# Will this change to a Trainium2 kernel pass its check?

The kernel runs 3 model parts in a row (pe, gru, lumina) on the 8 cores of one Trainium2 chip. It is written with Tile and Bass and kept as a source tree under src/, which a build step joins into one file. The check builds it, runs it in the instruction-level simulator with the race detector on, and compares the outputs with a reference. The source before the change passes.

## The change

~~~diff
--- a/src/pe/attention.py
+++ b/src/pe/attention.py
@@ -4,7 +4,7 @@
 PIECES = ((0, 512), (512, 768))
 BANKS_MAX, BANKS_SCORE, BANKS_OUT, BANKS_EARLY = banks.of("max")[::2], banks.of("score"), banks.of("out"), banks.of("tile")
 JOBS = [(j, h) for j in range(len(CHUNKS)) for h in range(2)]
-LEAD = 1
+SPARE = 9
 EARLY = 2
 LATER = (1, 3)
 class State:
@@ -12,11 +12,14 @@
         self.max_ring, self.score_ring = softmax.Pass(BANKS_MAX), softmax.Pass(BANKS_SCORE)
         self.early_ring = softmax.Pass(BANKS_EARLY)
         self.rows, self.scored, self.weighed, self.inverse, self.divided = {}, {}, {}, {}, {}
-        self.first, self.maxes = [], []
+        self.first, self.maxes, row = [], [], None
         for i, job in enumerate(JOBS):
             first, second, finish = max_units(k, self, job, self.early_ring if i < EARLY else self.max_ring)
-            (self.first if i < EARLY else self.maxes).extend(first)
-            self.maxes += [*second, finish]
+            self.first += first if i < EARLY else []
+            units = second if i < EARLY else first + second
+            self.maxes += [units[0], *([row] if row else []), *units[1:]]
+            row = finish
+        self.maxes.append(row)
     def early(self, k, count):
         for _ in range(count):
             self.first.pop(0)()
@@ -25,14 +28,15 @@
     j, h = job
     _, _, t0, n, _, _ = CHUNKS[j]
     tiles = n // P
+    m, marks = sb.pe_m1[:, h, 0:tiles], []
     def unit(t, i):
         k0, width = PIECES[i]
         softmax.max_unit(k, (ring, s.max_ring)[i], sb.pe_qa[:, h, t0 + t * P : t0 + (t + 1) * P], sb.pe_ka[:, h], k0, width, sb.pe_m2[:, h, t, i : i + 1])
+        if (t, i) == (tiles - 1, 1):
+            k.dve.after(*s.max_ring.read[s.max_ring.count - 1])
+            marks.append(k.dve.mark(nc.vector.reduce_max(out=m, in_=sb.pe_m2[:, h, 0:tiles], axis=AXIS.X)))
     def finish():
-        m = sb.pe_m1[:, h, 0:tiles]
-        k.dve.after(*s.max_ring.read[s.max_ring.count - 1])
-        mark = k.dve.mark(nc.vector.reduce_max(out=m, in_=sb.pe_m2[:, h, 0:tiles], axis=AXIS.X))
-        s.rows[job] = softmax.max_rows(k, m, mark, tiles, s.max_ring, sb.pe_qa[64:65, h, t0 : t0 + n], k.dve)
+        s.rows[job] = softmax.max_rows(k, m, marks[0], tiles, s.max_ring, sb.pe_qa[64:65, h, t0 : t0 + n], k.dve)
     return [lambda t=t: unit(t, 0) for t in range(tiles)], [lambda t=t: unit(t, 1) for t in range(tiles)], finish
 def units_of(job):
     tiles = 512 // CHUNKS[job[0]][3]
@@ -92,16 +96,17 @@
     for call in p.beside:
         maxes.pop(0)()
         call()
-    for _ in range(LEAD):
-        maxes.pop(0)()
+    beside = len(maxes)
     for i in range(len(units) + 2 + LATER[-1]):
         if i < len(units):
             score(k, s, *units[i])
-        if maxes:
+        if i in p.late:
+            p.late[i]()
+        while maxes and len(maxes) > beside - (i + 1) * beside / (len(units) - SPARE):
             maxes.pop(0)()
         if 2 <= i < len(units) + 2:
             job, t, tiles = units[i - 2]
-            k.pe.after(k.dve, p.values[min((t + tiles - 1) // 4, 2)])
+            k.pe.after(k.dve, p.values[2])
             value(k, s, job, t, tiles)
             if t + tiles == TILES:
                 later[i + LATER[0]] = lambda job=job: invert(k, s, job)
--- a/src/pe/first.py
+++ b/src/pe/first.py
@@ -125,16 +125,19 @@
     s.early(k, 1)
     f.value_product(1, 0, 1)
     s.early(k, 2)
+    f.value_product(1, 2, 3)
+    f.values(1)
     p = f.p
     k.norms, p.tables = f.n, f.tables[2]
-    def last():
-        k.pe.after(k.act, k.act.n)
-        f.angled(2, 0)
-        f.summed(2, 0, bank=project.BANK_SPARE)
-        f.values(1)
+    def value_product():
         f.value_product(2, 0, 1)
         p.last = f.marks[2]
-        f.values(2)
-    p.beside = (lambda: None, lambda: f.value_product(1, 2, 3), lambda: None, lambda: None, last)
+    def queries():
+        f.angled(2, 0)
+        k.pe.after(k.pool, k.cols)
+        f.summed(2, 0, bank=project.BANK_SPARE)
+    none = lambda: None
+    p.beside = (none, none, none, value_product, none, lambda: f.values(2))
+    p.late = {0: queries}
     return p, s
 
~~~

## Review

The diff's first file, src/pe/attention.py, moves reduce_max into unit() and changes the order of the max units; what do max_units, score, value and invert look like before the change?

~~~text
$ cat -n src/pe/attention.py | sed -n '1,80p'
1	from src.common import banks, softmax, tables
2	from src.common.names import AXIS, P
3	from src.pe.config import CHUNKS, SCALE, TILES
4	PIECES = ((0, 512), (512, 768))
5	BANKS_MAX, BANKS_SCORE, BANKS_OUT, BANKS_EARLY = banks.of("max")[::2], banks.of("score"), banks.of("out"), banks.of("tile")
6	JOBS = [(j, h) for j in range(len(CHUNKS)) for h in range(2)]
7	LEAD = 1
8	EARLY = 2
9	LATER = (1, 3)
10	class State:
11	    def __init__(self, k):
12	        self.max_ring, self.score_ring = softmax.Pass(BANKS_MAX), softmax.Pass(BANKS_SCORE)
13	        self.early_ring = softmax.Pass(BANKS_EARLY)
14	        self.rows, self.scored, self.weighed, self.inverse, self.divided = {}, {}, {}, {}, {}
15	        self.first, self.maxes = [], []
16	        for i, job in enumerate(JOBS):
17	            first, second, finish = max_units(k, self, job, self.early_ring if i < EARLY else self.max_ring)
18	            (self.first if i < EARLY else self.maxes).extend(first)
19	            self.maxes += [*second, finish]
20	    def early(self, k, count):
21	        for _ in range(count):
22	            self.first.pop(0)()
23	def max_units(k, s, job, ring):
24	    sb, nc = k.sb, k.nc
25	    j, h = job
26	    _, _, t0, n, _, _ = CHUNKS[j]
27	    tiles = n // P
28	    def unit(t, i):
29	        k0, width = PIECES[i]
30	        softmax.max_unit(k, (ring, s.max_ring)[i], sb.pe_qa[:, h, t0 + t * P : t0 + (t + 1) * P], sb.pe_ka[:, h], k0, width, sb.pe_m2[:, h, t, i : i + 1])
31	    def finish():
32	        m = sb.pe_m1[:, h, 0:tiles]
33	        k.dve.after(*s.max_ring.read[s.max_ring.count - 1])
34	        mark = k.dve.mark(nc.vector.reduce_max(out=m, in_=sb.pe_m2[:, h, 0:tiles], axis=AXIS.X))
35	        s.rows[job] = softmax.max_rows(k, m, mark, tiles, s.max_ring, sb.pe_qa[64:65, h, t0 : t0 + n], k.dve)
36	    return [lambda t=t: unit(t, 0) for t in range(tiles)], [lambda t=t: unit(t, 1) for t in range(tiles)], finish
37	def units_of(job):
38	    tiles = 512 // CHUNKS[job[0]][3]
39	    return [(job, t, tiles) for t in range(0, TILES, tiles)]
40	def score(k, s, job, t, tiles):
41	    sb, (j, h) = k.sb, job
42	    _, _, t0, n, _, _ = CHUNKS[j]
43	    probs = (sb.pe_PT0, sb.pe_PT1)[h]
44	    if t == 0:
45	        k.pe.after(k.dve, s.rows[job])
46	    free = (k.pe, s.weighed.get((j - 1, h, t + tiles - 1)))
47	    keys = [sb.pe_ka[:, h, u * P : (u + 1) * P] for u in range(t, t + tiles)]
48	    s.scored[job, t] = softmax.score_unit(k, s.score_ring, sb.pe_qa[:, h, t0 : t0 + n], keys, n, SCALE, probs[:, t : t + tiles, 0:n], free)
49	def value(k, s, job, t, tiles):
50	    sb, (j, h) = k.sb, job
51	    n = CHUNKS[j][3]
52	    probs = (sb.pe_PT0, sb.pe_PT1)[h]
53	    if t == 0:
54	        k.pe.after(k.dve, s.divided.get((j - 1, h)))
55	    for u in range(t, t + tiles):
56	        s.weighed[j, h, u] = softmax.value_unit(k, sb.bank(BANKS_OUT[h])[:, 0:n], sb.pe_va[:, u, h * P : h * P + P], probs[:, u, 0:n], s.scored[job, t], u == 0, u == TILES - 1)
57	def invert(k, s, job):
58	    sb, (j, h) = k.sb, job
59	    n = CHUNKS[j][3]
60	    mine, sums = softmax.halves(h == 1)
61	    k.act.after(k.pe, s.weighed[j, h, TILES - 1])
62	    k.act.after(k.dve, s.divided.get((j - 1, h)))
63	    k.act.chain(softmax.log(k, sb.pe_ln[mine, 0:n], sb.bank(BANKS_OUT[h])[sums, 0:n]))
64	    s.inverse[job] = k.act.mark(softmax.inverse(k, sb.pe_rl[mine, 0:n], sb.pe_ln[mine, 0:n]))
65	def divide(k, s, job):
66	    sb, (j, h) = k.sb, job
67	    _, _, _, n, each, own = CHUNKS[j]
68	    mine = softmax.halves(h == 1)[0]
69	    src = sb.bank(BANKS_OUT[h])[mine, 0:n].rearrange("p (c w) -> p c w", w=each)
70	    rec = sb.pe_rl[mine, 0:n].rearrange("p (c w) -> p c w", w=each)
71	    k.dve.after(k.act, s.inverse[job])
72	    s.divided[job] = k.dve.mark(k.nc.vector.tensor_mul(sb.pe_mix[mine, :, own : own + each], src, rec))
73	    if h == 1:
74	        k.pool.after(k.dve, s.divided[job])
75	        k.x.scatter(f"mix{j}", sb.pe_mixall[:, :, own : own + each], sb.pe_mix[:, :, own : own + each])
76	def begin(k, p, n):
77	    for which in range(2):
78	        p.turns[0, which].hold(k.pe)
79	    k.pe.after(k.pool, p.blank)
80	    k.pe.after(k.act, n.copied[TILES - 1])
~~~

Lines 10 to 75 showed that sb.pe_m1 and sb.pe_m2 are indexed by h but not by j, so jobs (0, h) and (1, h) share them, and that score waits on s.rows. From the fourth hunk of the diff: what does the rest of src/pe/attention.py do in its loop, and which waits do begin and the value branch hold?

~~~text
$ cat -n src/pe/attention.py | sed -n '76,130p'
76	def begin(k, p, n):
77	    for which in range(2):
78	        p.turns[0, which].hold(k.pe)
79	    k.pe.after(k.pool, p.blank)
80	    k.pe.after(k.act, n.copied[TILES - 1])
81	    return State(k)
82	def run(k, p, s):
83	    for i in (1, 2):
84	        p.turns[i, 1].hold(k.pe)
85	    for which in range(2):
86	        k.pe.after(k.act, p.raw[2, which])
87	    k.pe.after(*s.early_ring.read[s.early_ring.count - 1])
88	    tables.use(k, tables.ATTENTION)
89	    maxes = s.maxes
90	    units = [unit for job in JOBS for unit in units_of(job)]
91	    later = {}
92	    for call in p.beside:
93	        maxes.pop(0)()
94	        call()
95	    for _ in range(LEAD):
96	        maxes.pop(0)()
97	    for i in range(len(units) + 2 + LATER[-1]):
98	        if i < len(units):
99	            score(k, s, *units[i])
100	        if maxes:
101	            maxes.pop(0)()
102	        if 2 <= i < len(units) + 2:
103	            job, t, tiles = units[i - 2]
104	            k.pe.after(k.dve, p.values[min((t + tiles - 1) // 4, 2)])
105	            value(k, s, job, t, tiles)
106	            if t + tiles == TILES:
107	                later[i + LATER[0]] = lambda job=job: invert(k, s, job)
108	                later[i + LATER[1]] = lambda job=job: divide(k, s, job)
109	        if i in later:
110	            later[i]()
111	    return s
~~~

Lines 10 to 75 of src/pe/attention.py showed calls to softmax.Pass, softmax.max_unit and softmax.max_rows, imported from src.common. From those names in the diff: how do max_unit and max_rows count the ring, and which waits guard the m tile and the ring's banks?

~~~text
$ cat -n src/common/softmax.py | sed -n '1,75p'
1	from src.common.names import ACT, AXIS, P
2	class Pass:
3	    def __init__(self, banks):
4	        self.banks, self.count, self.written, self.read = banks, 0, {}, {}
5	    def take(self, k):
6	        u = self.count
7	        self.count += 1
8	        if u >= len(self.banks):
9	            k.pe.after(*self.read[u - len(self.banks)])
10	        return u, self.banks[u % len(self.banks)]
11	def max_unit(k, ring, q, keys, k0, n, out):
12	    nc = k.nc
13	    u, bank = ring.take(k)
14	    ps = k.sb.bank(bank, -(-n // 512))
15	    for at in range(0, n, 512):
16	        m = min(512, n - at)
17	        inst = nc.tensor.matmul(ps[:, at : at + m], lhsT=q, rhs=keys[:, k0 + at : k0 + at + m], start=True, stop=True)
18	    ring.written[u] = k.pe.mark(inst)
19	    k.dve.after(k.pe, ring.written[u])
20	    ring.read[u] = (k.dve, k.dve.mark(nc.vector.reduce_max(out=out, in_=ps[:, 0:n], axis=AXIS.X)))
21	def max_rows(k, m, mark, count, ring, q_row, copier):
22	    nc = k.nc
23	    u, bank = ring.take(k)
24	    ps = k.sb.bank(bank)[64:65, 0 : count * P]
25	    k.pe.after(k.dve, mark)
26	    for i in range(count):
27	        inst = nc.tensor.matmul(ps[:, i * P : (i + 1) * P], lhsT=m[:, i : i + 1], rhs=k.sb.k_minus[:, :], start=True, stop=True)
28	    ring.written[u] = k.pe.mark(inst)
29	    copier.after(k.pe, ring.written[u])
30	    copy = nc.scalar.copy if copier is k.act else nc.vector.tensor_copy
31	    ring.read[u] = (copier, copier.mark(copy(q_row, ps)))
32	    return ring.read[u][1]
33	def score_unit(k, ring, q, keys, n, scale, probs, probs_free):
34	    nc = k.nc
35	    u, bank = ring.take(k)
36	    ps = k.sb.bank(bank)[:, 0 : len(keys) * n].rearrange("p (t n) -> p t n", n=n)
37	    for t, tile in enumerate(keys):
38	        inst = nc.tensor.matmul(ps[:, t], lhsT=tile, rhs=q, start=True, stop=True)
39	    ring.written[u] = k.pe.mark(inst)
40	    k.act.after(k.pe, ring.written[u])
41	    k.act.after(*probs_free)
42	    ring.read[u] = (k.act, k.act.mark(nc.scalar.activation(out=probs, in_=ps, func=ACT.Exp, scale=scale)))
43	    return ring.read[u][1]
44	def value_unit(k, out, values, probs, probs_mark, first, last):
45	    k.pe.after(k.act, probs_mark)
46	    return k.pe.mark(k.nc.tensor.matmul(out, lhsT=values, rhs=probs, start=first, stop=last))
47	def halves(odd):
48	    return (slice(64, 128), slice(0, 64)) if odd else (slice(0, 64), slice(64, 128))
49	def log(k, out, sums):
50	    return k.nc.scalar.activation(out=out, in_=sums, func=ACT.Ln)
51	def inverse(k, out, logs):
52	    return k.nc.scalar.activation(out=out, in_=logs, func=ACT.Exp, scale=-1.0)
~~~

Lines 92 to 101 of src/pe/attention.py showed one pop per p.beside entry, and src/common/softmax.py lines 21 to 32 showed that max_rows takes a ring slot and waits on the mark. From the diff's last hunk: what do value_product, values, angled and summed do in src/pe/first.py?

~~~text
$ cat -n src/pe/first.py | sed -n '1,80p'
1	from src.common import banks, rope
2	from src.common.warm import warm
3	from src.pe import attention, norm, project
4	from src.pe.config import CHUNKS, TILES, by_block
5	IDLE = {0: 10, 1: 3, 2: 3, 3: 3}
6	def blank(k, i):
7	    sb, j, h = k.sb, i // 2 % 2, i % 2
8	    cols = slice(640 * j, 640 * j + 640)
9	    part, value = ((sb.pe_qa[64:128, h, cols], 0.0), (sb.pe_ka[64:128, h, cols], 1.0), (sb.pe_va[:, 5 * h : 5 * h + 5, 64:192], 1.0))[i // 4]
10	    k.pool.after(k.pool, k.pool.n)
11	    return k.pool.chain(k.nc.gpsimd.memset(part, value))
12	class First:
13	    def __init__(self, k, loads):
14	        self.k, self.loads, self.n, self.p = k, loads, norm.Norm(), project.Chunks()
15	        self.angles, self.fold, self.marks, self.tables = rope.Tables(k.sb.pe_angx, project.BANK_SPARE), project.Fold(), {}, {}
16	    def stats(self, *tiles):
17	        for t in tiles:
18	            norm.stats(self.k, self.n, t, self.loads.x[t])
19	            norm.rows(self.k, self.n, t)
20	            if t <= 5:
21	                self.blank(t + 2)
22	    def blank(self, *parts):
23	        for i in parts:
24	            self.p.blank = blank(self.k, i)
25	    def scale(self, t):
26	        norm.scale(self.k, self.n, t)
27	    def turn(self, t):
28	        norm.turn(self.k, self.n, t, banks.of("tile"), project.BANK_SPARE, IDLE.get(t, 0))
29	    def bias(self):
30	        project.fold_bias(self.k, self.fold, self.loads.qkv, self.loads.early)
31	    def gain(self):
32	        project.fold_gain(self.k, self.fold, self.loads.early)
33	    def ready(self, i):
34	        self.k.pe.after(self.k.act, self.fold.bias)
35	        self.k.pe.after(self.k.act, self.n.copied[min(4 * i + 3, TILES - 1)])
36	        self.k.pe.after(self.k.dve, self.fold.scaled)
37	    def product(self, i, which):
38	        project.product(self.k, self.p, i, CHUNKS[i], which)
39	    def value_product(self, i, *tiles):
40	        self.marks[i] = project.value_product(self.k, self.p, i, CHUNKS[i], tiles)
41	    def values(self, i):
42	        project.values(self.k, self.p, i, CHUNKS[i], self.marks[i], self.fold.bias)
43	    def spread(self, i, *parts):
44	        sb, c = self.k.sb, CHUNKS[i]
45	        self.loads.angles.done(self.k.pool)
46	        jobs = [(sb.pe_angn[:, a, c[0] : c[0] + c[1]], by_block(out, c)) for a, out in enumerate((sb.pe_cosT, sb.pe_sinT))]
47	        self.make = self.angles.spread(self.k, jobs, parts)
48	    def table(self, i):
49	        self.tables[i] = self.make()
50	    def angled(self, i, which):
51	        project.angled(self.k, self.p, i, CHUNKS[i], self.tables[i], which)
52	    def summed(self, i, which, line=None, bank=None):
53	        project.summed(self.k, self.p, i, CHUNKS[i], which, line or self.k.act, bank)
54	def run(k, loads):
55	    f = First(k, loads)
56	    loads.consts.done(k.pe)
57	    f.blank(0, 1)
58	    f.stats(0, 1)
59	    f.scale(0)
60	    f.turn(0)
61	    f.stats(2)
62	    f.scale(1)
63	    f.turn(1)
64	    f.stats(3)
65	    f.bias()
66	    f.scale(2)
67	    f.turn(2)
68	    f.stats(4)
69	    f.scale(3)
70	    f.gain()
71	    f.turn(3)
72	    f.scale(4)
73	    f.stats(5)
74	    f.spread(0, 0, 1)
75	    f.stats(6)
76	    f.spread(0, 2, 3)
77	    warm(k, project.BANK_SPARE, 3)
78	    f.ready(0)
79	    f.product(0, 1)
80	    f.turn(4)
~~~

Lines 39 to 53 of src/pe/first.py showed value_product, values, angled and summed handing over to src/pe/project.py, and line 15 gave rope.Tables the bank project.BANK_SPARE. From the last hunk: which calls of chunk 1 and chunk 2 stand in what order in the rest of run?

~~~text
$ cat -n src/pe/first.py | sed -n '80,142p'
80	    f.turn(4)
81	    f.product(0, 0)
82	    f.scale(5)
83	    f.turn(5)
84	    f.table(0)
85	    f.stats(7)
86	    f.spread(1, 0, 1)
87	    f.scale(6)
88	    f.turn(6)
89	    f.value_product(0, 0, 1)
90	    f.stats(8)
91	    f.spread(1, 2, 3)
92	    f.scale(7)
93	    f.turn(7)
94	    f.value_product(0, 2, 3)
95	    f.angled(0, 1)
96	    f.angled(0, 0)
97	    f.stats(9)
98	    f.scale(8)
99	    f.summed(0, 1)
100	    f.summed(0, 0, k.dve)
101	    f.table(1)
102	    f.spread(2, 0, 1, 2, 3)
103	    f.blank(8, 9)
104	    f.ready(1)
105	    f.product(1, 1)
106	    f.turn(8)
107	    f.scale(9)
108	    f.turn(9)
109	    f.angled(1, 1)
110	    f.product(1, 0)
111	    s = attention.begin(k, f.p, f.n)
112	    s.early(k, 2)
113	    f.summed(1, 1)
114	    f.table(2)
115	    f.ready(2)
116	    f.product(2, 1)
117	    f.angled(1, 0)
118	    s.early(k, 2)
119	    f.values(0)
120	    f.summed(1, 0)
121	    f.product(2, 0)
122	    f.angled(2, 1)
123	    s.early(k, 1)
124	    f.summed(2, 1)
125	    s.early(k, 1)
126	    f.value_product(1, 0, 1)
127	    s.early(k, 2)
128	    p = f.p
129	    k.norms, p.tables = f.n, f.tables[2]
130	    def last():
131	        k.pe.after(k.act, k.act.n)
132	        f.angled(2, 0)
133	        f.summed(2, 0, bank=project.BANK_SPARE)
134	        f.values(1)
135	        f.value_product(2, 0, 1)
136	        p.last = f.marks[2]
137	        f.values(2)
138	    p.beside = (lambda: None, lambda: f.value_product(1, 2, 3), lambda: None, lambda: None, last)
139	    return p, s
~~~

Lines 112 to 138 of src/pe/first.py showed early taking 8 units, and last waiting on k.act.n before angled(2, 0) and summed on BANK_SPARE. From project.summed, angled, value_product and values named there: which bank and which waits does each hold in src/pe/project.py?

~~~text
$ cat -n src/pe/project.py | sed -n '1,80p'
1	from src.common import banks, rope
2	from src.common.names import ACT, ALU, P
3	from src.pe.config import KC
4	BANK_Q, BANK_K, BANKS_TURN, BANK_V, BANK_SPARE = (banks.of(n) for n in ("q", "k", "pair", "v", "spare"))
5	class Fold:
6	    scaled = bias = 0
7	def fold_bias(k, f, weights, early):
8	    nc, sb = k.nc, k.sb
9	    weights.done(k.pe)
10	    early.done(k.pe)
11	    ps, pv = sb.bank(BANK_Q), sb.bank(BANK_K)[:, 0:P]
12	    for i in range(2):
13	        for c in range(KC):
14	            nc.tensor.matmul(ps[:, i : i + 1], lhsT=sb.w_qkv[:, i, c], rhs=sb.v_ba[:, c : c + 1], start=(c == 0), stop=False)
15	        inst = nc.tensor.matmul(ps[:, i : i + 1], lhsT=sb.v_bqkv[:, i], rhs=sb.k_ones[0:1, 0:1], start=False, stop=True)
16	    qk = k.pe.mark(inst)
17	    for c in range(KC):
18	        nc.tensor.matmul(pv, lhsT=sb.v_ba[:, c : c + 1].broadcast_to([P, P]), rhs=sb.w_qkv[:, 2, c], start=(c == 0), stop=False)
19	    f.qk, f.v = qk, k.pe.mark(nc.tensor.matmul(pv, lhsT=sb.k_ones[0:1, :], rhs=sb.v_bqkv[:, 2], start=False, stop=True))
20	    k.act.after(k.pe, f.v)
21	    f.bias = k.act.mark(nc.scalar.copy(sb.pe_cvb[:, :], pv))
22	def fold_gain(k, f, early):
23	    nc, sb, ps = k.nc, k.sb, k.sb.bank(BANK_Q)
24	    early.done(k.dve)
25	    gains = k.dve.mark(nc.vector.tensor_copy(sb.v_gaf[:, :], sb.v_ga[:, :]))
26	    k.dve.after(k.pe, f.qk)
27	    nc.vector.tensor_copy(sb.v_cqk[:, :], ps[:, 0:2])
28	    k.dve.after(k.pe, f.v)
29	    k.dve.after(k.dve, gains)
30	    for c in range(KC):
31	        inst = nc.vector.tensor_scalar_mul(sb.w_qkv[:, :, c], sb.w_qkv[:, :, c], sb.v_gaf[:, c : c + 1])
32	    f.scaled = k.dve.mark(inst)
33	class Chunks:
34	    def __init__(self):
35	        self.raw, self.angled, self.turns, self.values = {}, {}, {}, {}
36	def product(k, s, i, chunk, which):
37	    nc, sb = k.nc, k.sb
38	    _, _, t0, n, _, _ = chunk
39	    ps = sb.bank((BANK_Q, BANK_K)[which])[:, 0:n]
40	    k.pe.after(k.act, s.raw.get((i - 1, which)))
41	    for c in range(KC):
42	        inst = nc.tensor.matmul(ps, lhsT=sb.w_qkv[:, which, c], rhs=sb.pe_hT[:, c, t0 : t0 + n], start=(c == 0), stop=(c == KC - 1))
43	    k.act.after(k.pe, k.pe.mark(inst))
44	    k.act.after(k.dve, s.angled.get((i - 2, which)))
45	    s.raw[i, which] = k.act.mark(nc.scalar.activation(out=sb.pe_qb[:, i % 2, which, 0:n], in_=ps, func=ACT.Identity, bias=sb.v_cqk[:, which : which + 1], scale=1.0))
46	def value_product(k, s, i, chunk, tiles):
47	    nc, sb = k.nc, k.sb
48	    _, _, t0, n, _, _ = chunk
49	    ps = sb.bank(BANK_V)[:, 0:n]
50	    k.pe.after(k.dve, s.values.get(i - 1))
51	    for t in tiles:
52	        for c in range(KC):
53	            at = t0 + t * P
54	            inst = nc.tensor.matmul(ps[:, t * P : (t + 1) * P], lhsT=sb.pe_hT[:, c, at : at + P], rhs=sb.w_qkv[:, 2, c], start=(c == 0), stop=(c == KC - 1))
55	    return k.pe.mark(inst)
56	def angled(k, s, i, chunk, tables, which):
57	    sb = k.sb
58	    _, _, t0, n, _, _ = chunk
59	    cols, before = slice(t0, t0 + n), s.turns.get((i - 1, which))
60	    k.dve.after(k.act, tables)
61	    s.angled[i, which] = rope.products(
62	        k, sb.pe_qb[:, i % 2, which, 0:n], (k.act, s.raw[i, which]), sb.pe_cosT[:, cols], sb.pe_sinT[:, cols],
63	        sb.pe_t1[:, which, 0:n], sb.pe_t2[:, which, 0:n], before.turned if before else None,
64	    )
65	def summed(k, s, i, chunk, which, line, bank=None):
66	    sb = k.sb
67	    _, _, t0, n, _, _ = chunk
68	    cols, dst, before = slice(t0, t0 + n), (sb.pe_qa, sb.pe_ka)[which], s.turns.get((i - 1, which))
69	    if before:
70	        before.hold(k.pe)
71	    outs = [(slice(0, 64), dst[0:64, 0, cols], line), (slice(64, 128), dst[0:64, 1, cols], line)]
72	    bank = BANKS_TURN[which] if bank is None else bank
73	    s.turns[i, which] = rope.add(k, s.angled[i, which], bank, n, sb.pe_t1[:, which, 0:n], sb.pe_t2[:, which, 0:n], outs)
74	def values(k, s, i, chunk, mark, bias):
75	    nc, sb = k.nc, k.sb
76	    _, _, t0, n, _, _ = chunk
77	    ps = sb.bank(BANK_V)[:, 0:n].rearrange("p (t f) -> p t f", f=P)
78	    a, tiles = t0 // P, n // P
79	    k.dve.after(k.pe, mark)
80	    k.dve.after(k.act, bias)
~~~

Lines 65 to 80 of src/pe/project.py showed that summed passes its bank to rope.add and holds just the turn of chunk i-1. The diff drops a wait on k.act.n and waits on k.cols, while BANK_SPARE, p.late and turned are also in play. Where are k.cols and BANK_SPARE set, waited on and read in src?

~~~text
$ grep -rnE '\.cols\b|spare|SPARE|"(late|max|score|out|tile|pair)"|\.late\b|\.beside|p\.last|\.last\b|\.values\b|CHUNKS =|TILES =|attention\.run|def mark|def after|def chain|BANK_Q\b|BANK_V\b' src
src/main.py:19:        self.up_done, self.wo_done, self.down_done, self.cols, self.mod, self.norms, self.send_free = {}, 0, 0, 0, 0, None, 0
src/pe/first.py:15:        self.angles, self.fold, self.marks, self.tables = rope.Tables(k.sb.pe_angx, project.BANK_SPARE), project.Fold(), {}, {}
src/pe/first.py:28:        norm.turn(self.k, self.n, t, banks.of("tile"), project.BANK_SPARE, IDLE.get(t, 0))
src/pe/first.py:42:        project.values(self.k, self.p, i, CHUNKS[i], self.marks[i], self.fold.bias)
src/pe/first.py:77:    warm(k, project.BANK_SPARE, 3)
src/pe/first.py:119:    f.values(0)
src/pe/first.py:133:        f.summed(2, 0, bank=project.BANK_SPARE)
src/pe/first.py:134:        f.values(1)
src/pe/first.py:136:        p.last = f.marks[2]
src/pe/first.py:137:        f.values(2)
src/pe/first.py:138:    p.beside = (lambda: None, lambda: f.value_product(1, 2, 3), lambda: None, lambda: None, last)
src/pe/norm.py:30:def turn(k, s, t, banks, spare, idle):
src/pe/norm.py:33:    warm(k, spare, idle)
src/pe/config.py:4:TILES = TOKENS // P
src/pe/config.py:8:CHUNKS = ((0, 4, 0, 512, 64, 0), (4, 4, 512, 512, 64, 64), (8, 2, 1024, 256, 32, 128))
src/pe/output.py:22:    k.dve.after(k.pool, k.cols)
src/pe/layer.py:13:        self.early, self.late, self.consts, self.qkv = (Batch(tc, n) for n in ("early", "late", "consts", "qkv"))
src/pe/layer.py:23:    vectors.load_late(k, loads.late)
src/pe/layer.py:33:    k.cols = vectors.turn(k, loads.late, project.BANK_SPARE)
src/pe/layer.py:34:    silu = mod.condition(k, (k.pool, k.cols))
src/pe/layer.py:35:    attention.run(k, projected, s)
src/pe/layer.py:36:    k.sp.after(k.pe, projected.last)
src/pe/project.py:4:BANK_Q, BANK_K, BANKS_TURN, BANK_V, BANK_SPARE = (banks.of(n) for n in ("q", "k", "pair", "v", "spare"))
src/pe/project.py:11:    ps, pv = sb.bank(BANK_Q), sb.bank(BANK_K)[:, 0:P]
src/pe/project.py:23:    nc, sb, ps = k.nc, k.sb, k.sb.bank(BANK_Q)
src/pe/project.py:35:        self.raw, self.angled, self.turns, self.values = {}, {}, {}, {}
src/pe/project.py:39:    ps = sb.bank((BANK_Q, BANK_K)[which])[:, 0:n]
src/pe/project.py:49:    ps = sb.bank(BANK_V)[:, 0:n]
src/pe/project.py:50:    k.pe.after(k.dve, s.values.get(i - 1))
src/pe/project.py:77:    ps = sb.bank(BANK_V)[:, 0:n].rearrange("p (t f) -> p t f", f=P)
src/pe/project.py:84:    s.values[i] = k.dve.mark(inst)
src/pe/plan.py:3:X_TILES = W_DN + 45056
src/pe/attention.py:5:BANKS_MAX, BANKS_SCORE, BANKS_OUT, BANKS_EARLY = banks.of("max")[::2], banks.of("score"), banks.of("out"), banks.of("tile")
src/pe/attention.py:92:    for call in p.beside:
src/pe/attention.py:104:            k.pe.after(k.dve, p.values[min((t + tiles - 1) // 4, 2)])
src/gru/layer.py:22:        self.last = mark
src/gru/layer.py:24:    g, late = entry.g, output.Output(k, 2, 1, banks.of("late"))
src/gru/layer.py:32:    steps.run(k, g, entry.last, {0: start, 4: beside((angles, fold.shift)), 5: seed}, fills)
src/common/banks.py:3:    ("tile", (0, 1), "start", "qkv", ()),
src/common/banks.py:6:    ("pair", (4, 5), "start", "qkv", ()),
(57 lines in all)
~~~

The grep showed k.cols set at src/pe/layer.py line 33 and k.sp waiting on projected.last at line 36; p.last now marks value_product(2, 0, 1) before queries issues angled(2, 0). From those lines: what does k.sp do in src/pe/layer.py after that wait?

~~~text
$ cat -n src/pe/layer.py | sed -n '8,60p'
8	from src.pe import attention, first, load, mlp, output, project
9	from src.pe.config import TILES
10	class Loads:
11	    def __init__(self, k):
12	        tc = k.tc
13	        self.early, self.late, self.consts, self.qkv = (Batch(tc, n) for n in ("early", "late", "consts", "qkv"))
14	        self.angles, self.own = Batch(tc, "angles"), Batch(tc, "own")
15	        self.x = [Batch(tc, f"x{t}") for t in range(TILES)]
16	def start(k):
17	    loads = Loads(k)
18	    load.x_and_weights(k, loads.x, loads.qkv)
19	    consts.load(k, loads.consts)
20	    tables.use(k, tables.GATES)
21	    vectors.load_early(k, loads.early)
22	    load.angles(k, loads.angles)
23	    vectors.load_late(k, loads.late)
24	    return loads
25	def run(k):
26	    nc, sb = k.nc, k.sb
27	    loads = start(k)
28	    loads.x[TILES - 1].done(k.sp)
29	    for key, out, in_ in (*load.output_weights(k), *load.up_weights(k), *load.down_weights(k)[:4]):
30	        k.stream.push(key, out, in_)
31	    projected, s = first.run(k, loads)
32	    k.pe.after(k.act, projected.tables)
33	    k.cols = vectors.turn(k, loads.late, project.BANK_SPARE)
34	    silu = mod.condition(k, (k.pool, k.cols))
35	    attention.run(k, projected, s)
36	    k.sp.after(k.pe, projected.last)
37	    k.sp.after(k.dve, projected.turns[2, 0].raw)
38	    load.own_rows(k, loads.own)
39	    for key, out, in_ in (*load.down_weights(k)[4:], *lumina_load.mod_weights(k)[:1]):
40	        k.stream.push(key, out, in_)
41	    warm(k, attention.BANKS_SCORE[1], 12)
42	    mod_loads = lumina_load.mod_weights(k)
43	    k.x.arrived(k.sp, "mix2")
44	    for (key, out, in_), free in zip(mod_loads[1:3], ((k.pe, s.weighed[2, 1, 9]), (k.dve, s.divided[2, 1]))):
45	        k.stream.push(key, out, in_, [free])
46	    x_mark = output.own_transposed(k, loads.own, (s.max_ring.read[s.max_ring.count - 1],) * 2)
47	    k.stream.push(*mod_loads[3], [(k.dve, x_mark)])
48	    def idle(i):
49	        if i == 0:
50	            k.pe.after(k.dve, s.divided[2, 1])
51	            mod.columns(k, silu, (6, 7))
52	            warm(k, banks.of("warm_wo"), 4)
53	        else:
54	            k.mod = mod.columns(k, silu, (0, 1, 2, 3, 4, 5, 8))
55	            warm(k, banks.of("warm_wo"), 4)
56	    h2 = output.run(k, x_mark, s, idle)
57	    tables.use(k, tables.GELU)
58	    act, x2_mark = mlp.up(k, h2, (mod.BANK, mod.send(k, k.mod, h2)))
59	    tables.use(k, tables.GATES)
60	    for line in (k.act, k.dve):
~~~

Lines 36 to 40 of src/pe/layer.py showed k.sp waiting on projected.last and on turns[2, 0].raw before own_rows, down_weights[4:] and mod_weights are loaded; the destination tiles were not shown. From rope.add and turns: what do raw, turned and hold mean in src/common/rope.py, and which t1, t2 reads do they cover?

~~~text
$ cat -n src/common/rope.py | sed -n '1,75p'
1	from src.common.names import P
2	class Tables:
3	    def __init__(self, wide, bank):
4	        self.wide, self.bank, self.turned, self.copied = wide, bank, 0, 0
5	    def spread(self, k, jobs, parts=range(4)):
6	        nc, copies = k.nc, [(i, h) for i in range(len(jobs)) for h in range(2)]
7	        k.pool.after(k.pe, self.turned)
8	        for i, h in (copies[part] for part in parts):
9	            angles = jobs[i][0]
10	            n = angles.shape[1]
11	            src = angles.unsqueeze(3).broadcast_to([P, n, 32, 2])
12	            spread = k.pool.mark(nc.gpsimd.tensor_copy(self.wide[:, 4 * i : 4 * i + n, h], src))
13	        return lambda: self.turn(k, jobs, spread)
14	    def turn(self, k, jobs, spread):
15	        nc, sb = k.nc, k.sb
16	        k.pe.after(k.pool, spread)
17	        k.pe.after(k.act, self.copied)
18	        ps = sb.bank_bf(self.bank)
19	        for i, (angles, _) in enumerate(jobs):
20	            for t in range(angles.shape[1]):
21	                src = self.wide[:, 4 * i + t].rearrange("p h i two -> p (h i two)")
22	                inst = nc.tensor.transpose(ps[:, (4 * i + t) * P : (4 * i + t + 1) * P], src, sb.k_ident[:, :])
23	        self.turned = k.pe.mark(inst)
24	        k.act.after(k.pe, self.turned)
25	        for i, (angles, out) in enumerate(jobs):
26	            cols = ps[:, 4 * i * P : (4 * i + angles.shape[1]) * P]
27	            self.copied = k.act.mark(nc.scalar.copy(out, cols.rearrange("p (t c b) -> p t c b", c=8, b=16)))
28	        return self.copied
29	class Turn:
30	    def __init__(self, raw, turned, read):
31	        self.raw, self.turned, self.read = raw, turned, read
32	    def hold(self, line):
33	        for pair in self.read:
34	            line.after(*pair)
35	def products(k, raw, raw_mark, cos, sin, t1, t2, free):
36	    k.dve.after(*raw_mark)
37	    k.dve.after(k.pe, free)
38	    k.nc.vector.tensor_mul(t1, raw, cos)
39	    return k.dve.mark(k.nc.vector.tensor_mul(t2, raw, sin))
40	def add(k, mark, bank, n, t1, t2, outs):
41	    nc, sb = k.nc, k.sb
42	    ps = sb.bank(bank)[:, 0:n]
43	    k.pe.after(k.dve, mark)
44	    nc.tensor.matmul(ps, lhsT=sb.k_ident[:, :], rhs=t1, start=True, stop=False)
45	    turned = k.pe.mark(nc.tensor.matmul(ps, lhsT=sb.k_turn[:, :], rhs=t2, start=False, stop=True))
46	    read = []
47	    for rows, dst, line in outs:
48	        line.after(k.pe, turned)
49	        read.append((line, line.mark((nc.scalar.copy if line is k.act else nc.vector.tensor_copy)(dst, ps[rows]))))
50	    return Turn(mark, turned, read)
~~~

src/common/rope.py lines 43 to 50 showed that raw is the DVE mark of the products, while the PE reads of t1 and t2 end at turned; of the k.sp waits at src/pe/layer.py lines 36 and 37, the one on projected.last is the one on a PE mark. The earlier grep showed W_DN at src/pe/plan.py line 3. Where do pe_t1, pe_t2 and the streamed weights lie?

~~~text
$ cat -n src/pe/plan.py | sed -n '1,70p'
1	from src.common.names import BF, F32, P
2	W_QKV, W_O, W_UP, W_DN, A0 = 4096, 10240, 26624, 92160, 157696
3	X_TILES = W_DN + 45056
4	DN_HEAD = 16
5	ROWS = (
6	    ("w_qkv", W_QKV, (P, 3, 8, P), BF, "start", "qkv"),
7	    ("w_o", W_O, (P, 8, 1024), BF, "start", "wo"),
8	    ("w_up", W_UP, (P, 8, 8, 512), BF, "start", "up"),
9	    ("w_dn", W_DN, (P, DN_HEAD, 1024), BF, "start", "down"),
10	    ("w_dn_tail", W_DN + DN_HEAD * 2048, (P, 32 - DN_HEAD, 1024), BF, "att", "down"),
11	    ("pe_x", X_TILES, (P, 10, 1024), BF, "start", "qkv"),
12	    ("pe_hT", A0, (P, 8, 1280), BF, "start", "qkv"),
13	    ("pe_hn", W_DN + 32768, (P, 4, 1024), BF, "start", "qkv"),
14	    ("pe_qb", A0 + 20736, (P, 2, 2, 512), BF, "start", "qkv"),
15	    ("pe_t1", A0 + 26624, (P, 2, 512), BF, "start", "qkv"),
16	    ("pe_t2", W_DN + 40960, (P, 2, 512), BF, "start", "qkv"),
17	    ("pe_cvb", A0 + 28672, (P, P), F32, "start", "qkv"),
18	    ("pe_qa", A0 + 29184, (P, 2, 1280), BF, "start", "att"),
19	    ("pe_ka", A0 + 34304, (P, 2, 1280), BF, "start", "att"),
20	    ("pe_va", A0 + 39424, (P, 10, 256), BF, "start", "att"),
21	    ("pe_cosT", A0 + 44544, (P, 1280), BF, "start", "qkv"),
22	    ("pe_sinT", A0 + 47104, (P, 1280), BF, "start", "qkv"),
23	    ("pe_mixall", A0 + 49664, (P, 8, 160), BF, "start", "wo"),
24	    ("v_bqkv", A0 + 53504, (1, 3, P), BF, "start", "qkv"),
25	    ("pe_angn", A0 + 52224, (P, 2, 10, 32), BF, "start", "qkv"),
26	    ("pe_angx", W_DN + 43008, (P, 8, 2, 32, 2), BF, "start", "qkv"),
27	    ("pe_PT0", A0, (P, 10, 512), BF, "att", "att"),
28	    ("pe_PT1", A0 + 10240, (P, 10, 512), BF, "att", "att"),
29	    ("pe_m2", A0 + 20480, (P, 2, 4, 2), F32, "att", "att"),
30	    ("pe_m1", A0 + 20608, (P, 2, 4), BF, "att", "att"),
31	    ("pe_ln", A0 + 20672, (P, 512), F32, "att", "att"),
32	    ("pe_rl", A0 + 22720, (P, 512), F32, "att", "att"),
33	    ("pe_mix", A0 + 24768, (P, 8, 160), BF, "att", "wo"),
34	    ("pe_xo", A0 + 44544, (P, 2, 1024), BF, "att", "att"),
35	    ("pe_xT", A0 + 52224, (P, 8, 160), BF, "att", "wo"),
36	    ("pe_x2", A0, (P, 8, 160), F32, "wo", "down"),
37	    ("pe_x2b", A0 + 5120, (P, 8, 160), BF, "wo", "wo"),
38	    ("pe_c", A0 + 7680, (P, 8, 160), F32, "wo", "wo"),
39	    ("pe_sq", A0 + 12800, (P, 8, 160), BF, "wo", "wo"),
40	    ("pe_h2", A0 + 15360, (P, 8, 160), BF, "wo", "up"),
41	    ("pe_rstd", A0 + 17920, (P, 2, 160), F32, "wo", "wo"),
42	    ("pe_hid", A0 + 29184, (P, 32, 160), BF, "up", "down"),
43	    ("pe_y0", A0 + 19200, (P, 8, 160), BF, "down", "l_att"),
44	    ("pe_y0n", A0 + 21760, (P, 2, 1024), BF, "down", "l_qkv"),
45	)
~~~

src/pe/plan.py lines 10 and 16 place w_dn_tail from W_DN+32768 and pe_t2 from W_DN+40960, inside the tail's 32768 bytes. From down_weights in src/pe/layer.py line 39: where is that list built, and where is stream.push defined with its DMA engine?

~~~text
$ grep -rnE 'w_dn|def down_weights|def push|class Stream|stream =|dma_start|def own_rows|def after|def pump|def wait_ge|wait_ge|pe_t2' src
src/pe/mlp.py:38:                    k.stream.wait(k.pe, f"w_dn{j // 4}")
src/pe/mlp.py:39:            w = sb.w_dn[:, j] if j < DN_HEAD else sb.w_dn_tail[:, j - DN_HEAD]
src/pe/project.py:63:        sb.pe_t1[:, which, 0:n], sb.pe_t2[:, which, 0:n], before.turned if before else None,
src/pe/project.py:73:    s.turns[i, which] = rope.add(k, s.angled[i, which], bank, n, sb.pe_t1[:, which, 0:n], sb.pe_t2[:, which, 0:n], outs)
src/pe/plan.py:9:    ("w_dn", W_DN, (P, DN_HEAD, 1024), BF, "start", "down"),
src/pe/plan.py:10:    ("w_dn_tail", W_DN + DN_HEAD * 2048, (P, 32 - DN_HEAD, 1024), BF, "att", "down"),
src/pe/plan.py:16:    ("pe_t2", W_DN + 40960, (P, 2, 512), BF, "start", "qkv"),
src/pe/load.py:14:def own_rows(k, batch):
src/pe/load.py:26:def down_weights(k):
src/pe/load.py:29:    out = [(f"w_dn{g}", k.sb.w_dn[:, 4 * g : 4 * g + 4], src[:, 4 * g : 4 * g + 4]) for g in range(head)]
src/pe/load.py:32:        out.append((f"w_dn{g}", k.sb.w_dn_tail[:, at : at + 4], src[:, 4 * g : 4 * g + 4]))
src/common/lines.py:15:    def after(self, line, value):
src/common/lines.py:17:            self.e.wait_ge(line.sem, value)
src/common/lines.py:23:        engine.dma_start(out=out, in_=in_).then_inc(self.sem, 16)
src/common/lines.py:28:            line.e.wait_ge(self.sem, self.n)
src/common/stream.py:2:class Stream:
src/common/stream.py:8:    def push(self, key, out, in_, free=(), most=LANES):
src/common/stream.py:14:        self.sp.e.dma_start(out=out, in_=in_).then_inc(self.sems[lane], 16)
src/common/stream.py:29:            line.e.wait_ge(self.sems[lane], value)
src/common/results.py:22:            k.nc.sync.dma_start(out=dst[i], in_=src[i], cond=k.pid < 1)
src/common/exchange.py:21:            line.e.wait_ge(sem, value)
src/common/exchange.py:25:            line.e.wait_ge(self.left, sent)
~~~

src/pe/load.py line 32 sends w_dn5, when g is 5, into w_dn_tail at some at, which the grep left unshown; src/common/stream.py line 14 starts each push by DMA from self.sp. Does push, between its lines 8 and 14, wait on anything of PE that would order w_dn5 after summed(2, 0)?

~~~text
$ cat -n src/common/stream.py | sed -n '1,32p'
1	LANES = 6
2	class Stream:
3	    def __init__(self, tc, sp):
4	        self.sp = sp
5	        self.sems = [tc.alloc_semaphore(f"stream_{i}") for i in range(LANES)]
6	        self.count = 0
7	        self.at = {}
8	    def push(self, key, out, in_, free=(), most=LANES):
9	        i, lane = self.count, self.count % LANES
10	        if i >= most:
11	            self.arrived(self.sp, i - most)
12	        for line, mark in free:
13	            self.sp.after(line, mark)
14	        self.sp.e.dma_start(out=out, in_=in_).then_inc(self.sems[lane], 16)
15	        self.at[key] = i
16	        self.count += 1
17	    def pieces(self, key, parts, free=(), most=LANES):
18	        for i, (out, in_) in enumerate(parts):
19	            self.push((key, i), out, in_, free, most)
20	        self.at[key] = self.count - 1, len(parts)
21	    def wait(self, line, key):
22	        last, count = self.at[key] if isinstance(self.at[key], tuple) else (self.at[key], 1)
23	        for i in range(max(last - count + 1, last - LANES + 1), last + 1):
24	            self.arrived(line, i)
25	    def arrived(self, line, i):
26	        lane, value = i % LANES, 16 * (i // LANES + 1)
27	        name = f"stream_{lane}"
28	        if line.seen.get(name, 0) < value:
29	            line.e.wait_ge(self.sems[lane], value)
30	            line.seen[name] = value
~~~

src/common/stream.py lines 8 to 14 answer no: push waits on lane counts of earlier transfers and on free, which src/pe/layer.py line 40 leaves empty. The pe_t2 hazard therefore has no PE wait after the pe_t2 read in the lines read. load.own_rows and src/common/banks.py stayed unread, so BANK_SPARE sharing remains open. Does the check report a race between the w_dn_tail load and pe_t2?

## Verdict

1. The change moves angled(2, 0) and summed(2, 0) from p.beside into p.late[0], behind value_product(2, 0, 1), whose mark is p.last; it also reorders and paces the max units.
2. Score rows: CHUNKS gives tiles 4, 4, 2, so maxes holds 4+5+9+9+5+5+1 = 38 entries. Six beside pops reach row 0. The remaining 32 are paced over 50-9 = 41; rows 1 to 5 are entries 5, 14, 23, 28, 32, each popped before its score. Closed.
3. Values: value_product(2) waits on values(1) (project.py:50), issued earlier. Closed.
4. BANK_SPARE: queries waits on k.cols instead of k.act.n. Its sharing in banks.py and the accesses in mod.condition were not read. Open, weighed lower.
5. Heaviest: rope.py:44-45 makes PE read pe_t1 and pe_t2. plan.py:10 and 16 put pe_t2 at W_DN+40960, inside w_dn_tail, which starts at W_DN+16*2048 = W_DN+32768. layer.py:36-40 sends down_weights[4:] there after k.sp waits on projected.last and turns[2, 0].raw. Formerly p.last was marked after summed(2, 0) on PE, so it covered the pe_t2 read. Now it precedes that read, and raw marks the DVE products (rope.py:50), not the matmul. stream.py:8-14 adds no PE wait for this load, whose free layer.py:40 leaves empty. Unless the unread own_rows adds one, the load of w_dn5 likely races with the matmul reading pe_t2.

Forecast: data race.

## The check

~~~text
tile_stack_pe_gru_lumina.py: 47 modules, 2087 lines
E   concourse.bass_interp.WorkerRaceCondition: Worker process crashed during simulation: 1 (exit code 1), 2 (exit code 1), 3 (exit code 1), 4 (exit code 1), 5 (exit code 1), 6 (exit code 1), 7 (exit code 1), 8 (exit code 1)
E   Worker 1 raised bass_rust.RaceCondition: Single-core race (core 0)
E   WRITE(timed_kernel/w_dn_tail_121) without proper synchronization with prior op READ(timed_kernel/pe_t2_127) which is PE instruction #313, but this WRITE is only synchronized with PE instructions through #310. The current op is SDMA packets on HWDGE queue of SP (qSPDynamicHW) engines 0,1,2,3,4,5,6,7,8,9,10,11,12,13,14,15 (#47 on engine 0).
E   Prior Instruction I-976 :  PE Matmult out=[dt.float32@psum_banks_set+3584:[[4096, 128], [1, 256]]] in=[dt.bfloat16@timed_kernel/pe_t2_127_set:[[1024, 128], [1, 256]], dt.bfloat16@timed_kernel/k_mats_101_set+128:[[512, 128], [1, 128]]] start_tensor_calc=False stop_tensor_calc=True tile_size=(128, 128) tile_position=(0, 0)  update:S[line_pe]++1 layer=timed_kernel
E   Current Instruction I-1464 :  SP DMACopy wait:S[stream_3]>=32 out=[dt.bfloat16@timed_kernel/w_dn_tail_121_set+4096:[[16384, 128], [1024, 4], [1, 1024]]] in=[dt.bfloat16@pe_w_down_set+2621440:[[1024, 128], [131072, 4], [1, 1024]]] queue=qSPDynamicHW mode=Copy oob_is_err=True cce_op=AluOpType.bypass single_packet=False ant_dge_precooked=True  update:S[stream_3]+=16 layer=timed_kernel
E   Prior READ AP: PhysicalAccessPattern(ap=[[1024, 128], [1, 256]], offset=0, dtype=dt.bfloat16, dynamic_ap_info=None, memref='timed_kernel/pe_t2_127', memsetref='timed_kernel/pe_t2_127_set', shape_register=None, bass_ap=None)
E   Current WRITE AP: PhysicalAccessPattern(ap=[[16384, 128], [1024, 4], [1, 1024]], offset=4096, dtype=dt.bfloat16, dynamic_ap_info=None, memref='timed_kernel/w_dn_tail_121', memsetref='timed_kernel/w_dn_tail_121_set', shape_register=None, bass_ap=None)
E   Shadow view of prior READ:506
E   Shadow view of current WRITE:622
E   Prior Instruction Traceback:
E     File "test_sim_stack_pe_gru_lumina.py", line 1161, in test_tile_stack_pe_gru_lumina
E       _rtest()
E     File "test_sim_stack_pe_gru_lumina.py", line 867, in test_tile_stack_pe_gru_lumina
E       _ret = tile_stack_pe_gru_lumina_kernel(tc, ins, outs)
E     File "src/main.py:36, in tile_stack_pe_gru_lumina_kernel
E       schedule__run(k)
E     File "src/schedule.py:15, in schedule__run
E       schedule__stages(k)
E     File "src/schedule.py:20, in schedule__stages
E       y, entry, angles = pe_layer__run(k)
E     File "src/pe/layer.py:35, in pe_layer__run
E       pe_attention__run(k, projected, s)
E     File "src/pe/attention.py:104, in pe_attention__run
E       p.late[i]()
E     File "src/pe/first.py:138, in queries
E       f.summed(2, 0, bank=pe_project__BANK_SPARE)
E     File "src/pe/first.py:53, in summed
E       pe_project__summed(self.k, self.p, i, pe_config__CHUNKS[i], which, line or self.k.act, bank)
E     File "src/pe/project.py:73, in pe_project__summed
E       s.turns[i, which] = common_rope__add(k, s.angled[i, which], bank, n, sb.pe_t1[:, which, 0:n], sb.pe_t2[:, which, 0:n], outs)
E     File "src/common/rope.py:45, in common_rope__add
E       turned = k.pe.mark(nc.tensor.matmul(ps, lhsT=sb.k_turn[:, :], rhs=t2, start=False, stop=True))
E   Current Instruction Traceback:
E     File "test_sim_stack_pe_gru_lumina.py", line 1161, in test_tile_stack_pe_gru_lumina
E       _rtest()
E     File "test_sim_stack_pe_gru_lumina.py", line 867, in test_tile_stack_pe_gru_lumina
E       _ret = tile_stack_pe_gru_lumina_kernel(tc, ins, outs)
E     File "src/main.py:36, in tile_stack_pe_gru_lumina_kernel
E       schedule__run(k)
E     File "src/schedule.py:15, in schedule__run
...
E     File "src/common/stream.py:14, in push
E       self.sp.e.dma_start(out=out, in_=in_).then_inc(self.sems[lane], 16)
E   caused by RuntimeError: in instruction I-1464: OpDebugInfo(OpDebugInfoData { op_name: None, tensorizer_id: None, filename: Some("tile_stack_pe_gru_lumina.py"), lineno: Some(119), bass_funcname: Some("common_stream__Stream.push"), kernel_name: Some("test_tile_stack_pe_gru_lumina:timed_kernel"), 
E   (The other workers' errors are in this exception's `raised`, and on stderr.)
1 failed
~~~

## Finding the cause

The check answered yes: the w_dn_tail write at src/common/stream.py line 14 is ordered with PE through #310, while the pe_t2 read is PE #313 from src/common/rope.py line 45. The BANK_SPARE hazard stayed open. From the grep's src/common/banks.py: which banks do spare, score, out and max share, and in which stages?

~~~text
$ cat -n src/common/banks.py | sed -n '1,40p'
1	from src.common.stages import STAGES
2	ROWS = (
3	    ("tile", (0, 1), "start", "qkv", ()),
4	    ("q", (2,), "start", "qkv", ()),
5	    ("k", (3,), "start", "qkv", ()),
6	    ("pair", (4, 5), "start", "qkv", ()),
7	    ("v", (6,), "start", "qkv", ()),
8	    ("spare", (7,), "start", "qkv", ()),
9	    ("max", (0, 1, 2, 3), "qkv", "att", ("tile", "q", "k")),
10	    ("score", (4, 5), "att", "att", ()),
11	    ("out", (6, 7), "att", "att", ()),
12	    ("own", (2, 3), "wo", "wo", ()),
13	    ("wo", (0, 1, 2, 3), "wo", "wo", ("own",)),
14	    ("norm", (4, 5), "wo", "wo", ()),
15	    ("mod", (7,), "wo", "up", ()),
16	    ("warm_wo", (6,), "wo", "wo", ()),
17	    ("up", (0, 1, 2, 3, 6, 7, 4, 5), "up", "up", ("mod",)),
18	    ("down", (0, 1, 2, 3), "down", "down", ()),
19	    ("rows0", (4, 7), "gru_out", "gru_out", ()),
20	    ("gate_rx", (0, 1), "gru", "gru", ()),
21	    ("gate_z", (2, 3), "gru", "gru", ()),
22	    ("gate_h", (4,), "gru", "gru", ()),
23	    ("state", (5, 6), "down", "gru", ()),
24	    ("warm_gru", (7,), "gru", "gru", ()),
25	    ("shift", (7, 3), "gru", "gru", ("gate_z", "warm_gru")),
26	    ("angles", (1,), "gru", "gru", ("gate_rx",)),
27	    ("late", (1, 3), "gru", "gru_out", ("gate_rx", "gate_z", "shift", "angles")),
28	    ("norm_x", (0, 2), "gru_out", "l_in", ()),
29	    ("rows1_late", (5,), "gru_out", "l_in", ()),
30	    ("warm_in", (3,), "l_in", "l_in", ()),
31	    ("pack", (0, 1, 2), "l_qkv", "l_qkv", ()),
32	    ("mean", (3, 4, 5), "l_qkv", "l_qkv", ()),
33	    ("l_v", (6, 7), "l_qkv", "l_qkv", ()),
34	    ("l_score", (0, 1, 2), "l_att", "l_att", ()),
35	    ("l_max", (3, 4, 5), "l_att", "l_att", ()),
36	    ("l_out", (3, 4, 5), "l_att", "l_att", ("l_max",)),
37	    ("l_row", (6, 7), "l_att", "l_att", ()),
38	    ("warm_att", (7,), "l_att", "l_att", ("l_row",)),
39	    ("early", (7,), "l_att", "l_att", ("l_row", "warm_att")),
40	    ("part", (0, 1, 2, 6), "l_wo", "l_wo", ()),
~~~

src/common/banks.py showed spare on bank 7 and out on banks 6 and 7, so queries shares bank 7 with BANKS_OUT[1]. Since the diff replaced the wait on k.act.n by one on k.cols, which lines define mod.condition, vectors.turn and mod_weights?

~~~text
$ grep -rnE 'def condition|def turn\(|def mod_weights|BANK = |def silu|k\.act\.n|\.turned|own_transposed\(' src
src/pe/first.py:27:    def turn(self, t):
src/pe/norm.py:7:        self.stats, self.roots, self.rows, self.turned, self.copied = {}, {}, {}, {}, {}
src/pe/norm.py:26:    k.dve.after(k.pe, s.turned.get(t - 4))
src/pe/norm.py:30:def turn(k, s, t, banks, spare, idle):
src/pe/norm.py:38:    s.turned[t] = k.pe.mark(inst)
src/pe/norm.py:41:    k.act.after(k.pe, s.turned[t])
src/pe/output.py:5:def own_transposed(k, batch, free):
src/pe/layer.py:46:    x_mark = output.own_transposed(k, loads.own, (s.max_ring.read[s.max_ring.count - 1],) * 2)
src/pe/mlp.py:53:    def turn(self, chunks):
src/pe/mlp.py:59:        self.turned = k.pe.mark(inst)
src/pe/mlp.py:62:        k.act.after(k.pe, self.turned)
src/pe/project.py:63:        sb.pe_t1[:, which, 0:n], sb.pe_t2[:, which, 0:n], before.turned if before else None,
src/gru/state.py:33:def turn(k, g, s, zh, new, between):
src/common/arena.py:4:BANK = 512
src/common/rope.py:4:        self.wide, self.bank, self.turned, self.copied = wide, bank, 0, 0
src/common/rope.py:7:        k.pool.after(k.pe, self.turned)
src/common/rope.py:14:    def turn(self, k, jobs, spread):
src/common/rope.py:23:        self.turned = k.pe.mark(inst)
src/common/rope.py:24:        k.act.after(k.pe, self.turned)
src/common/rope.py:31:        self.raw, self.turned, self.read = raw, turned, read
src/common/vectors.py:49:def turn(k, batch, bank):
src/lumina/project.py:48:def turn(k, i, mark):
src/lumina/mod.py:4:BANK = banks.of("mod")
src/lumina/mod.py:8:def condition(k, cols):
src/lumina/load.py:11:def mod_weights(k):
~~~

The grep gave the definition of condition at src/lumina/mod.py line 8, and no line in the printed list that reads bank 7 by itself; mod.BANK is bank 7 by src/common/banks.py line 15. From that line: does condition read or write bank 7 on ACT, which the dropped wait on k.act.n would have covered?

~~~text
$ cat -n src/lumina/mod.py | sed -n '1,35p'
1	from src.common import banks, vectors
2	from src.common.names import ACT, P
3	from src.lumina.config import GAIN_A, GAIN_M, KC, SHIFT_A
4	BANK = banks.of("mod")
5	def vector(k, which, c=0, count=1):
6	    at = KC * which + c
7	    return k.sb.l_mod[:, :, :].rearrange("p r j -> p (r j)")[:, at : at + count]
8	def condition(k, cols):
9	    nc, sb = k.nc, k.sb
10	    cond = vectors.col(k, "lumina_cond", 0, KC)
11	    k.act.after(*cols)
12	    k.pool.after(*cols)
13	    k.pool.after(k.act, k.act.mark(nc.scalar.activation(out=sb.l_th[:, :], in_=cond, func=ACT.Tanh, scale=0.5)))
14	    k.pool.chain(nc.gpsimd.tensor_mul(sb.l_c0[:, :], sb.l_th[:, :], cond))
15	    k.pool.chain(nc.gpsimd.tensor_add(sb.l_c0[:, :], sb.l_c0[:, :], cond))
16	    return k.pool.mark(nc.gpsimd.tensor_scalar_mul(sb.l_silu[:, :], sb.l_c0[:, :], 0.5))
17	def chunk(k, j, silu):
18	    nc, sb = k.nc, k.sb
19	    w, key, at = {5: (sb.l_w_mod2, "l_mod2", 0), 6: (sb.l_w_mod1, "l_mod0", 0), 7: (sb.l_w_mod1, "l_mod0", 1), 8: (sb.l_w_mod3, "l_mod3", 0)}.get(
20	        j, (sb.l_w_mod0, "l_mod1", j)
21	    )
22	    k.pe.after(k.pool, silu)
23	    k.stream.wait(k.pe, key)
24	    for c in range(KC):
25	        inst = nc.tensor.matmul(sb.bank(BANK)[:, j : j + 1], lhsT=w[:, c, at * P : (at + 1) * P], rhs=sb.l_silu[:, c : c + 1], start=(c == 0), stop=(c == KC - 1))
26	    return inst
27	def columns(k, silu, blocks):
28	    for j in blocks:
29	        inst = chunk(k, j, silu)
30	    return k.pe.mark(inst)
31	def send(k, mark, past):
32	    for line, m in past:
33	        k.pool.after(line, m)
34	    nc, sb = k.nc, k.sb
35	    k.dve.after(k.pe, mark)
~~~

The grep placed vectors.turn at src/common/vectors.py line 49, called with BANK_SPARE at src/pe/layer.py line 33. From that line: which engine copies its PSUM result away, and does the mark returned as k.cols come after the last read of bank 7?

~~~text
$ cat -n src/common/vectors.py | sed -n '45,75p'
45	    for name, a, b in HEADS:
46	        at = COL[name][0]
47	        for i, src in enumerate((a, b)):
48	            batch.load(engine, k.sb.v_rows[at : at + 1, 64 * i : 64 * i + 64], ins[src][:].rearrange("(r p) -> r p", r=1))
49	def turn(k, batch, bank):
50	    nc, sb = k.nc, k.sb
51	    n = N_ALL
52	    ps = sb.bank_bf(bank)[:, 0:n]
53	    batch.done(k.pe)
54	    k.act.after(k.pe, k.pe.mark(nc.tensor.transpose(ps, sb.v_rows[0:n, :], sb.k_ident[0:n, 0:n])))
55	    k.pool.after(k.act, k.act.mark(nc.scalar.copy(sb.v_cols[:, 0:n], ps)))
56	    nc.gpsimd.tensor_mul(sb.v_bols[:, :], col(k, "pe_b_o", 0, 8), col(k, "pe_ls_a", 0, 8))
57	    return k.pool.chain(nc.gpsimd.tensor_mul(sb.v_bdls[:, :], col(k, "pe_b_down", 0, 8), col(k, "pe_ls_m", 0, 8)))
~~~

The grep showed mod_weights in src/lumina/load.py line 11, whose first entry follows the same k.sp waits at src/pe/layer.py line 39. From that: which tile does the first entry fill?

~~~text
$ cat -n src/lumina/load.py | sed -n '1,30p'
1	def rows(k, name):
2	    return k.ins[name][:, :].rearrange("(k p) n -> p k n", p=128)
3	def projection_weights(k):
4	    ins, sb = k.ins, k.sb
5	    q, key, v = rows(k, "lumina_w_q"), rows(k, "lumina_w_k"), rows(k, "lumina_w_v")
6	    parts = ((0, q[:, :, 0:128]), (128, key[:, :, 0:128]), (256, q[:, :, 128:192]), (320, key[:, :, 128:192]), (384, v))
7	    return [(f"l_qkv{i}", sb.l_w_qkv[:, :, at : at + src.shape[2]], src) for i, (at, src) in enumerate(parts)]
8	def output_weights(k):
9	    w, sb = k.ins["lumina_w_o"], k.sb
10	    return [("l_w_o0", sb.l_w_o[:, 0], w[0:128, :]), ("l_w_o1", sb.l_w_o[0:64, 1], w[128:192, :])]
11	def mod_weights(k):
12	    sb, src = k.sb, rows(k, "lumina_w_mod")
13	    parts = ((sb.l_w_mod1, 768, 256), (sb.l_w_mod0, 0, 640), (sb.l_w_mod2, 640, 128), (sb.l_w_mod3, 1024, 128))
14	    return [(f"l_mod{i}", dst[:, :, :], src[:, :, at : at + n]) for i, (dst, at, n) in enumerate(parts)]
15	def mlp_weights(k):
16	    sb, out = k.sb, []
17	    for key, dst, name in (("l_gate", sb.l_w_gate, "lumina_w_gate"), ("l_up", sb.l_w_up, "lumina_w_up")):
18	        src = rows(k, name)
19	        out.append((key, [(dst[:, c], src[:, c]) for c in range(src.shape[1])]))
20	    src = rows(k, "lumina_w_down")
21	    out.append(("l_down", [(sb.l_w_down[:, c, at : at + 512], src[:, c, at : at + 512]) for c in range(src.shape[1]) for at in range(0, 1536, 512)]))
22	    return out
23	def angles(k, batch):
24	    for i, name in enumerate(("lumina_cos", "lumina_sin")):
25	        batch.load(k.nc.gpsimd, k.sb.l_angn[:, i], k.ins[name][:, :].rearrange("(t p) d -> p t d", p=128))
~~~

The lines answer the three questions: condition's ACT step touches no PSUM bank; in src/common/vectors.py lines 54 to 57 ACT copies bank 7 and Pool waits for it, so k.cols covers that read; the first mod_weights entry fills l_w_mod1. Does a p.last taken from the turn of queries order the w_dn_tail load?

The message names the SP DMA that writes w_dn_tail (offset 4096 elements, w_dn5) against PE #313, the matmul at src/common/rope.py line 45 that reads pe_t2. src/pe/plan.py places pe_t2 at W_DN+40960, where that piece begins. src/pe/layer.py lines 36 and 37 let SP wait for projected.last on PE and for turns[2, 0].raw, the DVE products. The change moved summed(2, 0) into queries, run at i = 0 of the attention loop, but left p.last at the mark of value_product(2, 0, 1), which is now earlier. By the message SP is synchronized with PE through #310, so the read at #313 has no wait ahead of the overwrite. Before the change, summed(2, 0) preceded p.last on PE.

~~~diff
--- a/src/pe/first.py
+++ b/src/pe/first.py
@@ -131,11 +131,11 @@
     k.norms, p.tables = f.n, f.tables[2]
     def value_product():
         f.value_product(2, 0, 1)
-        p.last = f.marks[2]
     def queries():
         f.angled(2, 0)
         k.pe.after(k.pool, k.cols)
         f.summed(2, 0, bank=project.BANK_SPARE)
+        p.last = p.turns[2, 0].turned
     none = lambda: None
     p.beside = (none, none, none, value_product, none, lambda: f.values(2))
     p.late = {0: queries}
~~~

The check likely passes. SP will wait for the mark of the second matmul of summed(2, 0), which follows value_product(2, 0, 1) on PE, so both the pe_t2 read and the pe_hT and w_qkv reads precede the loads. The unread load.own_rows leaves a small doubt.

~~~text
tile_stack_pe_gru_lumina.py: 47 modules, 2087 lines
Relative error of output 0 in the simulator: 2.944e-03
Relative error of output 1 in the simulator: 4.073e-03
Relative error of output 2 in the simulator: 4.554e-03
1 passed
~~~

The fix was run again with one part left out at a time (lines of the changed kernel):
- src/pe/first.py:134: not needed, the check passes without it.
- src/pe/first.py:139: needed, the last part left.

What is left of the fix, which passes:

~~~diff
--- a/src/pe/first.py
+++ b/src/pe/first.py
@@ -136,6 +136,7 @@
         f.angled(2, 0)
         k.pe.after(k.pool, k.cols)
         f.summed(2, 0, bank=project.BANK_SPARE)
+        p.last = p.turns[2, 0].turned
     none = lambda: None
     p.beside = (none, none, none, value_product, none, lambda: f.values(2))
     p.late = {0: queries}
~~~

## Why

The change moved summed(2, 0) from p.beside into queries, run at i = 0 of the loop in src/pe/attention.py, but left p.last at the mark of value_product(2, 0, 1), which now precedes it on PE. In src/pe/layer.py, SP waits for projected.last and for turns[2, 0].raw, a DVE mark, before the load into w_dn_tail that overwrites pe_t2 (src/pe/plan.py). The check reported a RaceCondition: that write was synchronized with PE through #310, while the matmul at src/common/rope.py line 45 read pe_t2 as #313. With p.last = p.turns[2, 0].turned after summed(2, 0) as the sole addition, the check passed.

In these runs, the load over pe_t2 raced when the awaited p.last mark preceded the last matmul reading pe_t2, and held when it was that matmul's own mark or a later PE one.

Read before the verdict: src/pe/attention.py:1-80, src/pe/attention.py:76-130, src/common/softmax.py:1-75, src/pe/first.py:1-80, src/pe/first.py:80-142, src/pe/project.py:1-80, src/pe/layer.py:8-60, src/common/rope.py:1-75, src/pe/plan.py:1-70, src/common/stream.py:1-32.
